# Will this change to a Trainium2 kernel pass its check?

The kernel runs 3 model parts in a row (sdxl, openelm, qwen317) on the 8 cores of one Trainium2 chip. It is written with Tile and Bass and kept as a source tree under src/, which a build step joins into one file. The check builds it, runs it in the instruction-level simulator with the race detector on, and compares the outputs with a reference. The source before the change passes.

## The change

~~~diff
--- a/src/common/consts.py
+++ b/src/common/consts.py
@@ -30,7 +30,8 @@
         nc.vector.tensor_scalar_mul(weigh[:, n, :], k.sums[32], twice[:, n : n + 1])
 def moves(k):
     nc, ident = k.nc, k.ident[:]
-    k.spread, own, halves = k.tile("spread"), k.tile("s_own_rows"), k.tile("o_halves")
+    k.spread, k.ident32, own, halves = k.tile("spread"), k.tile("ident32"), k.tile("s_own_rows"), k.tile("o_halves")
+    nc.scalar.copy(k.ident32[:], ident)
     for t in (k.spread[:], own[:], halves[0:64]):
         nc.gpsimd.memset(t, 0.0)
     rows = ident.rearrange("p (j h r q) -> p r j h q", j=2, h=2, r=2)
--- a/src/common/exchange.py
+++ b/src/common/exchange.py
@@ -4,18 +4,21 @@
 GROUPS = [list(range(CORES))]
 class Exchange:
     def __init__(self, k):
-        self.k, self.block, self.cc, self.sems, self.flying, self.arrivals = k, None, None, {}, [], []
+        self.k, self.block, self.cc, self.sems, self.flying, self.sent, self.arrivals = k, None, None, {}, [], {}, []
     def open(self, names, sends):
         self.close()
         tiles = [self.k.tile(n) for n in names if ":" not in n]
         self.block = self.k.tc.collective(replica_groups=GROUPS, shared_outs=[t[:] for t in tiles], sems=len(names) + sends)
         self.cc = self.block.__enter__()
         self.sems, self.local = dict(zip(names, self.cc.sems)), list(self.cc.sems[len(names) :])
-    def settle(self):
-        for name, local, inc, src in self.flying:
+    def settle(self, count=None):
+        now, self.flying = (self.flying, []) if count is None else (self.flying[:count], self.flying[count:])
+        for name, local, inc, src in now:
             assert self.k.arena.regions[name].last >= self.k.arena.now, f"{name} is gone, its packets may not be"
-            self.cc.wait_inc(local, inc, acquire_for_writing=[src], block_collective=True)
-        self.flying = []
+            self.sent[local] = self.cc.wait_inc(local, inc, acquire_for_writing=[src], block_collective=True)
+    def gates(self):
+        waits, self.arrivals = self.arrivals, []
+        return [self.sent.get(local, arrival) for local, arrival in waits], [arrival for _, arrival in waits]
     def close(self):
         if self.block is not None:
             self.settle()
@@ -30,7 +33,7 @@
         self.flying.append((source, local, local_inc, src))
         arrival = self.cc.wait_inc(self.sems[name], inc, acquire=[dst])
         if critical:
-            self.arrivals.append(arrival)
+            self.arrivals.append((local, arrival))
     def gather(self, name, src, pattern, dst=None, critical=True):
         self._broadcast(name, src, dst, critical, repeat=pattern)
     def scatter(self, name, src, pattern, dst=None, critical=True):
--- a/src/common/norms.py
+++ b/src/common/norms.py
@@ -22,11 +22,14 @@
         nc.vector.tensor_scalar(out=out, in0=x, scalar1=ps[:, 0:1], scalar2=rstd, op0=ALU.subtract, op1=ALU.mult)
     if meanwhile:
         meanwhile()
-def rms_split(k, out, x, eps, width, parts, tag, gain=None, meanwhile=None):
+def rms_split(k, out, x, eps, width, parts, tag, gain=None, copy=None, meanwhile=None):
     nc, s, sq = k.nc, k.tile(f"{tag}_small"), k.tile(f"{tag}_sq")
     ps, rstd = k.bank("stat", [128, 1]), s[:, 4:5]
     for n, (sums, cols) in enumerate(parts):
         nc.scalar.activation(sq[:, cols], x[:, cols], ACT.Square, accum_out=s[:, n : n + 1])
+    if copy is not None:
+        nc.vector.tensor_copy(copy, x)
+        x = copy
     for n, (sums, cols) in enumerate(parts):
         nc.tensor.matmul(ps[:], sums, s[:, n : n + 1], start=n == 0, stop=n == len(parts) - 1)
     nc.vector.tensor_scalar(out=rstd, in0=ps[:], scalar1=1.0 / width, scalar2=eps, op0=ALU.mult, op1=ALU.add)
--- a/src/common/stream.py
+++ b/src/common/stream.py
@@ -7,9 +7,8 @@
     def __init__(self, k, loads, depth=8):
         self.k, self.todo, self.count, self.gates, self.small = k, list(loads), 0, [], []
         self.sems = [k.tc.alloc_semaphore(f"stream{n}") for n in range(depth)]
-    def gate(self, arrivals):
-        self.gates = [inst.ins for inst in arrivals]
-        arrivals.clear()
+    def gate(self, gates):
+        self.gates = gates
     def start(self, small=3):
         k, (name, parts) = self.k, self.todo.pop(0)
         tile, sem = k.tile(name), self.sems[self.count % len(self.sems)]
@@ -18,8 +17,9 @@
         with k.tc.tile_critical(name=f"load_{name}", done={(sem, 16 * len(pieces)): [tile]}) as section:
             for part, src in pieces:
                 k.nc.sync.dma_start(out=part, in_=src).then_inc(sem, 16)
-        for inst in self.gates:
-            after(k.tc, section, inst, "the stream pauses for an exchange")
+        for inst in self.gates[0] if self.gates else ():
+            after(k.tc, section, inst.ins, "the stream pauses for an exchange")
+        self.gates = self.gates[-1:]
         for _ in range(min(small, len(self.small))):
             self.small.pop(0)()
     def flush(self):
--- a/src/openelm/attn.py
+++ b/src/openelm/attn.py
@@ -48,11 +48,11 @@
             nc.tensor.matmul(out[32 * j : 32 * j + 32, :], mT[:, t, :], rhs, start=False, stop=t == 5)
     h2 = k.tile("o_h2")
     rms_split(k, h2[:], out[:], cfg.EPS, cfg.WIDTH, [(k.sums[32], slice(0, cfg.PIECE))], "o_rms2", k.tile("o_row_g_m")[:], meanwhile=lambda: k.filler.take(1))
-    k.exchange.settle()
     src = turned(k, strides(h2, 3))[:].rearrange("p m (j h q) -> p m j h q", j=4, h=2)
     for half in range(2):
         hT = k.tile(f"o_h2T{half}")
         k.copy("va"[half], hT[:].rearrange("p (m j) q -> p m j q", m=3), src[:, :, :, half, :])
         k.exchange.gather(f"o_h2T_all{half}", hT[:].rearrange("p n q -> p (n q)"), "R p c -> S p R c", critical=half == 0)
+    k.exchange.settle()
     nc.scalar.copy(k.tile("o_x1")[:], out[:])
 
--- a/src/openelm/ffn.py
+++ b/src/openelm/ffn.py
@@ -23,10 +23,13 @@
 def send_parts(k, half):
     part = k.tile(f"o_part{half}")
     k.exchange.scatter(f"o_part_all{half}", part[:], "R (S q) j c -> S (j q) R c", dst=k.tile(f"o_part_all{half}")[0:64, :, :], critical=half == 0)
-def total(k, half, group):
-    ps, got = k.bank(group, [P, cfg.PIECE]), k.tile(f"o_part_all{half}")
-    chain(k.nc, ps[:], ((k.tile("o_halves")[0:64, half, :], got[0:64, r, :]) for r in range(8)))
-    k.nc.vector.tensor_add(k.tile(f"o_y{half}")[:], ps[:], k.tile("o_x1")[:])
+def begin(k, group):
+    ps = k.bank(group, [P, cfg.PIECE])
+    k.nc.tensor.matmul(ps[:], k.ident32[:], k.tile("o_x1")[:], start=True, stop=False)
+    return ps
+def total(k, half, ps):
+    got = k.tile(f"o_part_all{half}")
+    chain(k.nc, ps[:], ((k.tile("o_halves")[0:64, half, :], got[0:64, r, :]) for r in range(8)), first=False)
 def store(k, half, engine="s"):
     every, rows = k.tile(f"o_y_all{half}"), k.outs[1].rearrange("(h s q) n -> h q s n", h=2, s=8)
     for j in range(4):
--- a/src/openelm/qkv.py
+++ b/src/openelm/qkv.py
@@ -40,6 +40,7 @@
     nc.scalar.activation(k.tile("o_small")[:, 7:8], k.minus_half[:], ACT.Exp)
     nc.vector.tensor_reduce(out=k.tile("o_qk_small")[:, 0:3], in_=sq[:, 0:3, :], axis=X, op=ALU.add)
     rotate(k, ps, slice(0, 3))
+    k.exchange.settle()
     k.filler.take(2)
     pq = k.bank("tr", [P, 3, P], BF16)
     for h in range(3):
--- a/src/qwen317/inputs.py
+++ b/src/qwen317/inputs.py
@@ -21,10 +21,10 @@
     for n, ((to, frm, count), _) in enumerate(moves()):
         assert n or (to, count) == (0, cfg.PIECE)
         k.nc.tensor.matmul(ps[:, to : to + count], k.tile("q_place")[:, n, :], y[:, frm : frm + count], start=n == 0, stop=False)
-def run(k):
+def run(k, total):
     nc, y, h, w = k.nc, k.tile("o_y0"), k.tile("q_h"), k.tile("q_weigh")
     parts = [(w[:, 0, :], slice(0, 128)), (w[:, 1, :], slice(128, 384))]
-    rms_split(k, h[:], y[:], cfg.EPS, cfg.WIDTH, parts, "q_rms", meanwhile=lambda: k.filler.take(1))
+    rms_split(k, h[:], total[:], cfg.EPS, cfg.WIDTH, parts, "q_rms", copy=y[:], meanwhile=lambda: k.filler.take(1))
     hT, ps, gain = k.tile("q_hT"), turned(k, [*strides(h, 3), h[:, 0:P]]), column(k, "qwen317_g_m", "vectors3").rearrange("p (m j) -> p m j", j=5)
     src = ps[:].rearrange("p m (j n) -> p m j n", j=4)
     out = hT[:, 0:12, :].rearrange("p (m j) q -> p m j q", m=3)
--- a/src/schedule.py
+++ b/src/schedule.py
@@ -31,7 +31,7 @@
     k.arena.now = AT[stage]
     k.stream.pump()
 def resume(k, stage):
-    k.stream.gate(k.exchange.arrivals)
+    k.stream.gate(k.exchange.gates())
     at(k, stage)
 def sdxl(k):
     load.columns(k)
@@ -96,7 +96,6 @@
     o_inputs.run(k)
     at(k, "o_qkv")
     o_qkv.run(k)
-    k.exchange.settle()
     at(k, "o_kv")
     o_qkv.share_kv(k)
     resume(k, "o_attn")
@@ -110,15 +109,17 @@
     ffn.send_out(k, 1)
     o_ffn.critical(k, 0, "mm")
     ffn.send_parts(k, 0)
-    k.stream.gate(k.exchange.arrivals)
+    k.exchange.settle(1)
+    k.stream.gate(k.exchange.gates())
     k.filler.add(o_ffn.background(k, 1, "bg"))
     k.filler.take(8)
+    y1 = o_ffn.begin(k, "wide")
     at(k, "o_red0")
+    o_ffn.total(k, 0, y1)
+    at(k, "q_in")
+    q_inputs.run(k, y1)
     k.exchange.settle()
-    o_ffn.total(k, 0, "wide")
-    at(k, "q_in")
-    q_inputs.run(k)
-    k.stream.gate(k.exchange.arrivals)
+    k.stream.gate(k.exchange.gates())
     ffn.reduce(k, 0, ffn.begin(k, 0, "wide"))
     k.filler.drain()
     k.exchange.open(["q_part_all", "q_part_all:1", *LAST], sends=2)
@@ -127,7 +128,9 @@
     k.arena.set_banks(tr=(0, 1), mm=(2, 3, 6, 7), bg=(4, 5), wide=(0, 1), warm=(4,))
     q_ffn.run(k, lambda: (ffn.send_out(k, 0), k.exchange.to_first("o_y_all0", k.tile("o_y0")[:])))
     y2 = q_ffn.begin(k)
-    o_ffn.total(k, 1, "bg")
+    y1 = o_ffn.begin(k, "bg")
+    o_ffn.total(k, 1, y1)
+    k.nc.vector.tensor_copy(k.tile("o_y1")[:], y1[:])
     warm(k, 12)
     k.exchange.to_first("o_y_all1", k.tile("o_y1")[:])
     for par in (1, 0):
--- a/src/sdxl/ffn.py
+++ b/src/sdxl/ffn.py
@@ -18,6 +18,7 @@
         k.nc.vector.tensor_mul(view(tmp[:, :, 0:n]), turn[:, :, halves_of, par, :], view(gain))
         k.nc.vector.tensor_add(own[:], tmp[:, :, 0:n], bias)
         k.exchange.gather(f"s_h3T_all{name}", own[:].rearrange("p k n -> p (k n)"), "R p c -> S p R c", critical=par == 1)
+    k.exchange.settle()
 def hidden(k, par, half=None):
     hT = k.tile("s_h3T_all0" if half is None else f"s_h3T_all1{half}")
     lo, tokens = (0, 256) if half is None else (128 * half, 128)
@@ -35,8 +36,8 @@
     names = ["s_h3T_all10", "s_h3T_all11", "s_hid1", *(f"s_w{n}{j}" for n in ("gate", "up", "down") for j in range(2))]
     steps = [(hidden(k, 1, half), [(k.tile(f"s_part1{half}"), down(k, 1, half))]) for half in range(2)]
     pipeline.mlp(k, banks, [k.tile(n) for n in names], k.tile("s_hid1"), [k.tile(f"s_act{n}") for n in range(5)], steps)
+    send_parts(k, 1)
     k.exchange.settle()
-    send_parts(k, 1)
 def send_parts(k, par):
     for half, name in enumerate((f"s_part_all{par}", f"s_part_all{par}:1")):
         dst = k.tile(f"s_part_all{par}")[64 * half : 64 * half + 64, :, :]
--- a/src/sdxl/plan.py
+++ b/src/sdxl/plan.py
@@ -21,6 +21,7 @@
     region("bias_rows", [3, 1280], BF16, "start", "q_in"),
     region("group_sums", [2, 128], F32, "start", "end"),
     region("sums_tmp", [64], F32, "start", "start"),
+    region("ident32", [128], F32, "start", "q_ffn"),
     region("spread", [4, 128], F32, "start", "q_in"),
 ]
 SMALL = [
--- a/src/sdxl/selfattn.py
+++ b/src/sdxl/selfattn.py
@@ -80,4 +80,5 @@
     products(k, 1, (0, 1))
     products(k, 1, (2, 3))
     send(k, 1)
+    k.exchange.settle()
 
~~~

## Review

The diff reworks when Exchange.settle waits, and its new gates returns gates from a dictionary named sent, so the first place to read is src/common/exchange.py. How are sources acquired for writing, which semaphores are cleared or reused, and what do close and to_first do with the flying list and the arrivals?

~~~text
$ cat -n src/common/exchange.py | sed -n '1,60p'
1	from concourse import mybir
2	from concourse.replica_groups import get_cc_xor_peer_info
3	from src.common.core import CORES
4	GROUPS = [list(range(CORES))]
5	class Exchange:
6	    def __init__(self, k):
7	        self.k, self.block, self.cc, self.sems, self.flying, self.arrivals = k, None, None, {}, [], []
8	    def open(self, names, sends):
9	        self.close()
10	        tiles = [self.k.tile(n) for n in names if ":" not in n]
11	        self.block = self.k.tc.collective(replica_groups=GROUPS, shared_outs=[t[:] for t in tiles], sems=len(names) + sends)
12	        self.cc = self.block.__enter__()
13	        self.sems, self.local = dict(zip(names, self.cc.sems)), list(self.cc.sems[len(names) :])
14	    def settle(self):
15	        for name, local, inc, src in self.flying:
16	            assert self.k.arena.regions[name].last >= self.k.arena.now, f"{name} is gone, its packets may not be"
17	            self.cc.wait_inc(local, inc, acquire_for_writing=[src], block_collective=True)
18	        self.flying = []
19	    def close(self):
20	        if self.block is not None:
21	            self.settle()
22	            self.block.__exit__(None, None, None)
23	            self.block = None
24	    def _broadcast(self, name, src, dst, critical, **form):
25	        dst, local = self.k.tile(name)[:] if dst is None else dst, self.local.pop()
26	        inc = self.cc.remote_dma_broadcast_einops(dst, src, remote_sem=self.sems[name], local_sem=local, **form)
27	        self._announce(name, inc, local, self.k.nc.gpsimd.remote_dma_broadcast_local_sem_inc, src, dst, critical)
28	    def _announce(self, name, inc, local, local_inc, src, dst, critical=True):
29	        source = next(n for n, t in self.k.tiles.items() if t.tensor.name == src.tensor.name)
30	        self.flying.append((source, local, local_inc, src))
31	        arrival = self.cc.wait_inc(self.sems[name], inc, acquire=[dst])
32	        if critical:
33	            self.arrivals.append(arrival)
34	    def gather(self, name, src, pattern, dst=None, critical=True):
35	        self._broadcast(name, src, dst, critical, repeat=pattern)
36	    def scatter(self, name, src, pattern, dst=None, critical=True):
37	        self._broadcast(name, src, dst, critical, rearrange=pattern)
38	    def swap(self, name, src):
39	        dst, sem, local = self.k.tile(name)[:], self.sems[name], self.local.pop()
40	        for arm in self.k.tc.SwitchCoreId([mybir.EngineType.Pool], n=128):
41	            peer = get_cc_xor_peer_info(arm.logical, 1)
42	            engines = bin(peer.peer_dma_mask).count("1")
43	            self.cc.remote_dma(dst, src, remote_sem=sem, local_sem=local, pid=peer.peer_pid, routing_id=peer.peer_routing_id, dma_engine_mask=peer.peer_dma_mask)
44	        self._announce(name, engines, local, engines, src, dst)
45	    def to_first(self, name, src):
46	        dst, sem = self.k.tile(name), self.sems[name]
47	        for arm in self.k.tc.SwitchCoreId([mybir.EngineType.Pool], n=128):
48	            rank = arm.logical % CORES
49	            if rank:
50	                peer = get_cc_xor_peer_info(arm.logical, rank)
51	                self.cc.remote_dma(dst[:, rank, :], src, remote_sem=sem, pid=peer.peer_pid, routing_id=peer.peer_routing_id, dma_engine_mask=peer.peer_dma_mask)
52	            else:
53	                peers = [get_cc_xor_peer_info(arm.logical + r, r) for r in range(1, CORES)]
54	                self.k.nc.gpsimd.tensor_copy(dst[:, 0, :], src)
55	                self.cc.wait_inc(sem, sum(bin(p.peer_dma_mask).count("1") for p in peers), acquire=[dst[:]])
~~~

The exchange file shows one local semaphore per gather, scatter or swap and none in to_first, a wait with acquire_for_writing per source in settle, and close always settling; clearing is not shown there. From the hunks of src/schedule.py: in which order do stages, settles, gates and opens run, and which banks are set when the new accumulations begin?

~~~text
$ cat -n src/schedule.py | sed -n '1,80p'
1	from src.common import consts, vectors
2	from src.common.arena import Arena
3	from src.common.core import Core
4	from src.common.exchange import Exchange
5	from src.common.order import Filler, warm
6	from src.common.pipeline import Sems
7	from src.common.stages import AT
8	from src.common.stream import Stream
9	from src.openelm import attn as o_attn
10	from src.openelm import ffn as o_ffn
11	from src.openelm import inputs as o_inputs
12	from src.openelm import load as o_load
13	from src.openelm import plan as o_plan
14	from src.openelm import qkv as o_qkv
15	from src.qwen317 import ffn as q_ffn
16	from src.qwen317 import inputs as q_inputs
17	from src.qwen317 import load as q_load
18	from src.qwen317 import plan as q_plan
19	from src.sdxl import ckv, crossattn, ffn, ln1, load, oproj, qkv, selfattn
20	from src.sdxl import config as cfg
21	from src.sdxl.plan import REGIONS
22	LOADS = [
23	    "s_wk", "s_wv", "s_wq", "s_mem", "s_wckv", "s_wo",
24	    *[f"s_w{n}{j}{part}" for n in ("cq", "co") for part in range(2) for j in range(2)],
25	    *[f"s_w{n}{j}" for n in ("gate", "up", "down") for j in range(2)],
26	    "o_wq0", "o_wq1", "o_wkv", "o_wo0", "o_wo1", "o_wo2", *[f"o_w{n}{c}" for n in ("gate", "up", "down") for c in range(2)],
27	    *[f"q_wgate{j}" for j in range(6)], *[f"q_wup{j}" for j in range(6)], *[f"q_wdown{m}" for m in range(6)],
28	]
29	LAST = ["s_y_all0", "o_y_all0", "o_y_all1", "q_y_all"]
30	def at(k, stage):
31	    k.arena.now = AT[stage]
32	    k.stream.pump()
33	def resume(k, stage):
34	    k.stream.gate(k.exchange.arrivals)
35	    at(k, stage)
36	def sdxl(k):
37	    load.columns(k)
38	    k.find_index()
39	    load.x_tiles(k)
40	    consts.early(k, cfg.EPS)
41	    qkv.prepare(k)
42	    load.pad(k)
43	    k.exchange.open(["s_kv_peer", "s_op_all", "s_op_all:1", "s_ckv_all"], sends=4)
44	    consts.moves(k)
45	    consts.sums(k)
46	    small = vectors.load(k) + load.own_rows(k)
47	    k.later = o_load.rope_inputs(k) + o_load.mask_inputs(k) + o_load.gains(k)
48	    k.nc.gpsimd.tensor_copy(k.tile("s_cols32")[:], k.tile("s_cols")[:])
49	    k.stream.pump(until="s_wq")
50	    k.stream.small = small
51	    k.arena.set_banks(tr=(0, 1, 6, 7), warm=(5,))
52	    at(k, "s_ln1")
53	    k.stream.flush()
54	    warm(k, 16)
55	    ln1.run(k)
56	    at(k, "s_qkv")
57	    k.arena.set_banks(tr=(0, 1), mm=(2, 3, 4, 5), acc=(6, 7), stat=(7,), row=(2, 3, 4, 5), wide_row=(2, 4), warm=(6,))
58	    qkv.run(k)
59	    at(k, "s_attn")
60	    selfattn.attend(k)
61	    k.arena.now = AT["s_ckv"]
62	    ckv.project(k)
63	    x1 = oproj.begin(k)
64	    o_load.rope(k)
65	    o_load.mask(k)
66	    q_inputs.place(k)
67	    warm(k, 8)
68	    resume(k, "s_oproj")
69	    oproj.self_out(k, x1)
70	    h3T, h2T = ["s_h3T_all10", "s_h3T_all11", "s_h3T_all0"], ["o_h2T_all0", "o_h2T_all1"]
71	    k.exchange.open([*h3T, "s_part_all1", "s_part_all1:1", "o_kvT_all", *h2T], sends=8)
72	    at(k, "s_cq")
73	    crossattn.queries(k)
74	    at(k, "s_cattn")
75	    crossattn.attend(k)
76	    at(k, "s_co")
77	    oproj.cross_out(k)
78	    at(k, "s_ln3")
79	    ffn.norm_and_gather(k)
80	    resume(k, "s_ffn1")
~~~

The printed lines 1 to 80 cover the first half of the schedule and its bank sets up to s_ffn1, so the bank question for the new accumulations is still open. What do the lines after 80 show of bank sets, settles, gates, opens and stage order around o_red0, q_in and the two totals?

~~~text
$ cat -n src/schedule.py | sed -n '81,160p'
81	    k.arena.set_banks(tr=(0, 1), mm=(4, 5, 2, 3), wide=(6,), stat=(7,), warm=(7,))
82	    y1 = ffn.begin(k, 1, "wide")
83	    warm(k, 12)
84	    ffn.critical(k, "mm")
85	    resume(k, "s_red1")
86	    k.arena.set_banks(tr=(0, 1), mm=(2, 3, 6), bg=(4, 5), wide=(6, 3), acc=(7,), stat=(7,), warm=(7,))
87	    k.filler.add(ffn.background(k, 0, "bg"))
88	    k.filler.take(4)
89	    warm(k, 2)
90	    ffn.reduce(k, 1, y1)
91	def openelm(k):
92	    k.arena.now = AT["o_in"]
93	    o_load.pad(k)
94	    k.stream.pump()
95	    k.nc.gpsimd.memset(k.tile("o_V")[:, :, :, 64:65], 1.0)
96	    o_inputs.run(k)
97	    at(k, "o_qkv")
98	    o_qkv.run(k)
99	    k.exchange.settle()
100	    at(k, "o_kv")
101	    o_qkv.share_kv(k)
102	    resume(k, "o_attn")
103	    o_attn.attend(k)
104	    at(k, "o_wo")
105	    o_attn.project(k)
106	    k.filler.drain()
107	    warm(k, 14)
108	    resume(k, "o_ffn0")
109	    k.exchange.open(["o_part_all0", "o_part_all1", "q_hT_all", "s_part_all0", "s_part_all0:1", "s_y_all1"], sends=5)
110	    ffn.send_out(k, 1)
111	    o_ffn.critical(k, 0, "mm")
112	    ffn.send_parts(k, 0)
113	    k.stream.gate(k.exchange.arrivals)
114	    k.filler.add(o_ffn.background(k, 1, "bg"))
115	    k.filler.take(8)
116	    at(k, "o_red0")
117	    k.exchange.settle()
118	    o_ffn.total(k, 0, "wide")
119	    at(k, "q_in")
120	    q_inputs.run(k)
121	    k.stream.gate(k.exchange.arrivals)
122	    ffn.reduce(k, 0, ffn.begin(k, 0, "wide"))
123	    k.filler.drain()
124	    k.exchange.open(["q_part_all", "q_part_all:1", *LAST], sends=2)
125	def qwen(k):
126	    at(k, "q_ffn")
127	    k.arena.set_banks(tr=(0, 1), mm=(2, 3, 6, 7), bg=(4, 5), wide=(0, 1), warm=(4,))
128	    q_ffn.run(k, lambda: (ffn.send_out(k, 0), k.exchange.to_first("o_y_all0", k.tile("o_y0")[:])))
129	    y2 = q_ffn.begin(k)
130	    o_ffn.total(k, 1, "bg")
131	    warm(k, 12)
132	    k.exchange.to_first("o_y_all1", k.tile("o_y1")[:])
133	    for par in (1, 0):
134	        ffn.store(k, par)
135	    o_ffn.store(k, 0)
136	    o_ffn.store(k, 1, "a")
137	    at(k, "q_out")
138	    q_ffn.finish(k, y2)
139	    q_ffn.store(k)
140	def run_all(tc, ins, outs):
141	    k = Core(tc, ins, outs)
142	    with tc.sbuf_pool(name="arena", bufs=1) as sbuf, tc.psum_pool(name="banks", bufs=1) as psum, tc.manual_schedule():
143	        k.arena = Arena(sbuf, psum, REGIONS + o_plan.REGIONS + q_plan.REGIONS)
144	        loads = {**load.weights(k), **o_load.weights(k), **q_load.weights(k)}
145	        k.stream = Stream(k, [(name, loads[name]) for name in LOADS])
146	        k.exchange, k.filler, k.sems = Exchange(k), Filler(), Sems(k)
147	        sdxl(k)
148	        openelm(k)
149	        qwen(k)
150	        k.exchange.close()
~~~

Lines 110 to 124 and the hunks of the diff show settle leaving o_red0 for a place behind q_in. The assert on line 16 of exchange.py needs source regions alive at every new settle. Which tiles are sent, and from which calls, across src/?

~~~text
$ grep -rnE 'exchange\.|def send|ident32|set_banks|\bat\(k|arena\.now' src
src/sdxl/selfattn.py:47:def send(k, par):
src/sdxl/selfattn.py:50:    k.exchange.scatter(name, k.tile(f"s_op{par}")[:], "R (S q) j c -> S (j q) R c", dst=dst)
src/sdxl/selfattn.py:75:    k.exchange.settle()
src/sdxl/ckv.py:18:    k.exchange.gather("s_ckv_all", own[:].rearrange("p t c -> p (t c)"), "R p c -> S p R c", dst=k.tile("s_ckv_all")[:].rearrange("p r t c -> p r (t c)"), critical=False)
src/sdxl/ffn.py:20:        k.exchange.gather(f"s_h3T_all{name}", own[:].rearrange("p k n -> p (k n)"), "R p c -> S p R c", critical=par == 1)
src/sdxl/ffn.py:38:    k.exchange.settle()
src/sdxl/ffn.py:40:def send_parts(k, par):
src/sdxl/ffn.py:43:        k.exchange.scatter(name, k.tile(f"s_part{par}{half}")[:], "R (S q) j c -> S (j q) R c", dst=dst, critical=par == 1)
src/sdxl/ffn.py:55:def send_out(k, par):
src/sdxl/ffn.py:56:    k.exchange.to_first(f"s_y_all{par}", k.tile(f"s_y{par}")[:])
src/sdxl/qkv.py:27:    k.exchange.swap("s_kv_peer", kv[:])
src/sdxl/qkv.py:28:    k.exchange.arrivals.clear()
src/qwen317/inputs.py:34:    k.exchange.gather("q_hT_all", hT[:].rearrange("p n q -> p (n q)"), "R p c -> S p R c")
src/qwen317/ffn.py:24:        k.exchange.scatter(name, src, "R (S q) j c -> S (j q) R c", dst=k.tile("q_part_all")[64 * n : 64 * n + 64, :, :])
src/qwen317/ffn.py:33:    k.exchange.to_first("q_y_all", y[:])
src/schedule.py:30:def at(k, stage):
src/schedule.py:31:    k.arena.now = AT[stage]
src/schedule.py:34:    k.stream.gate(k.exchange.arrivals)
src/schedule.py:35:    at(k, stage)
src/schedule.py:43:    k.exchange.open(["s_kv_peer", "s_op_all", "s_op_all:1", "s_ckv_all"], sends=4)
src/schedule.py:51:    k.arena.set_banks(tr=(0, 1, 6, 7), warm=(5,))
src/schedule.py:52:    at(k, "s_ln1")
src/schedule.py:56:    at(k, "s_qkv")
src/schedule.py:57:    k.arena.set_banks(tr=(0, 1), mm=(2, 3, 4, 5), acc=(6, 7), stat=(7,), row=(2, 3, 4, 5), wide_row=(2, 4), warm=(6,))
src/schedule.py:59:    at(k, "s_attn")
src/schedule.py:61:    k.arena.now = AT["s_ckv"]
src/schedule.py:71:    k.exchange.open([*h3T, "s_part_all1", "s_part_all1:1", "o_kvT_all", *h2T], sends=8)
src/schedule.py:72:    at(k, "s_cq")
src/schedule.py:74:    at(k, "s_cattn")
src/schedule.py:76:    at(k, "s_co")
src/schedule.py:78:    at(k, "s_ln3")
src/schedule.py:81:    k.arena.set_banks(tr=(0, 1), mm=(4, 5, 2, 3), wide=(6,), stat=(7,), warm=(7,))
src/schedule.py:86:    k.arena.set_banks(tr=(0, 1), mm=(2, 3, 6), bg=(4, 5), wide=(6, 3), acc=(7,), stat=(7,), warm=(7,))
src/schedule.py:92:    k.arena.now = AT["o_in"]
src/schedule.py:97:    at(k, "o_qkv")
src/schedule.py:99:    k.exchange.settle()
src/schedule.py:100:    at(k, "o_kv")
src/schedule.py:104:    at(k, "o_wo")
src/schedule.py:109:    k.exchange.open(["o_part_all0", "o_part_all1", "q_hT_all", "s_part_all0", "s_part_all0:1", "s_y_all1"], sends=5)
src/schedule.py:113:    k.stream.gate(k.exchange.arrivals)
(59 lines in all)
~~~

Beside the list of sends, the regions that hold the sources decide the assert. Which stages bound the send sources, the accumulated tiles o_x1 and o_y0, and the regions that could overlap the new 512 byte region in the plans?

~~~text
$ grep -rnE 'region\("(s_kv|s_own|s_op|s_part|s_ckv|s_h3|s_send|s_x1|o_x1|o_y|o_part|o_kv|o_h2|q_hT|o_halves|q_h"|s_hid|s_attn|s_KV|q_place|q_weigh|o_K|s_K|s_V|s_at|s_x|o_small|sums|spread|group)|^STAGES|\bAT\b.*=' src
src/sdxl/plan.py:22:    region("group_sums", [2, 128], F32, "start", "end"),
src/sdxl/plan.py:23:    region("sums_tmp", [64], F32, "start", "start"),
src/sdxl/plan.py:24:    region("spread", [4, 128], F32, "start", "q_in"),
src/sdxl/plan.py:29:    region("s_xown", [1280], BF16, "start", "s_oproj"),
src/sdxl/plan.py:47:    region("s_kv", [1418], BF16, "start", "s_attn"),
src/sdxl/plan.py:48:    region("s_kv_peer", [1418], BF16, "start", "s_attn"),
src/sdxl/plan.py:56:    region("s_op_all", [8, 320], BF16, "start", "s_oproj"),
src/sdxl/plan.py:57:    region("s_own_rows", [2, 2, 128], BF16, "start", "s_oproj"),
src/sdxl/plan.py:59:    region("s_ckv", [2, 160], BF16, "s_ckv", "s_cq"),
src/sdxl/plan.py:60:    region("s_ckv_all", [8, 2, 160], BF16, "start", "s_cattn"),
src/sdxl/plan.py:63:    region("s_Vc", [20, 65], BF16, "s_cq", "s_cattn"),
src/sdxl/plan.py:79:    region("s_h3", [640], BF16, "s_ln3", "s_ln3"),
src/sdxl/plan.py:82:    region("s_h3T_all0", [8, 320], BF16, "s_oproj", "o_wo"),
src/sdxl/plan.py:84:    region("s_hid1", [5, 256], BF16, "s_ffn1", "s_ffn1"),
src/sdxl/plan.py:85:    region("s_hid0", [5, 256], BF16, "s_red1", "o_wo"),
src/sdxl/plan.py:87:    region("s_part_all1", [8, 320], BF16, "s_oproj", "s_red1"),
src/sdxl/plan.py:89:    region("s_part_all0", [8, 320], BF16, "o_ffn0", "q_in"),
src/qwen317/plan.py:6:    region("q_weigh", [2, 128], F32, "start", "q_in"),
src/qwen317/plan.py:12:    region("q_h", [384], BF16, "q_in", "q_in"),
src/qwen317/plan.py:13:    region("q_hT", [16, 16], BF16, "q_in", "q_ffn"),
src/qwen317/plan.py:14:    region("q_hT_all", [8, 256], BF16, "o_ffn0", "q_ffn"),
src/qwen317/plan.py:15:    region("q_place", [4, 128], BF16, "s_ckv", "q_ffn"),
src/common/stages.py:5:AT = {name: n for n, name in enumerate(ORDER)}
src/openelm/plan.py:13:    region("o_halves", [2, 128], BF16, "start", "q_ffn"),
src/openelm/plan.py:32:    region("o_kvT", [128], BF16, "o_kv", "o_wo"),
src/openelm/plan.py:33:    region("o_kvT_all", [8, 96], BF16, "s_oproj", "o_attn"),
src/openelm/plan.py:37:    region("o_small", [8], F32, "o_kv", "o_attn"),
src/openelm/plan.py:41:    region("o_h2", [384], BF16, "o_wo", "o_wo"),
src/openelm/plan.py:43:    region("o_x1", [384], F32, "o_wo", "q_ffn"),
src/openelm/plan.py:48:    region("o_part0", [4, 384], BF16, "o_ffn0", "o_red0"),
src/openelm/plan.py:49:    region("o_part1", [4, 384], BF16, "o_ffn0", "q_out"),
src/openelm/plan.py:51:    region("o_y0", [384], BF16, "o_red0", "q_out"),
src/openelm/plan.py:52:    region("o_y1", [384], BF16, "q_ffn", "end"),
~~~

The greps showed o_part0 ending at o_red0, o_x1 and o_halves at q_ffn, and s_kv at s_attn, but not the regions behind s_part00, s_part01 and the h3 sources. The moved settle now runs at q_in. What do the plan lines give as first and last stages of these sources, and what lies beside the new region?

~~~text
$ cat -n src/sdxl/plan.py | sed -n '10,89p'
10	    region("ones", [128], BF16, "start", "q_in"),
11	    region("ones32", [128], F32, "start", "s_ln3"),
12	    region("eps_row", [2], F32, "start", "s_ln3"),
13	    region("regroup", [64], BF16, "start", "s_oproj"),
14	    region("by_piece", [128], BF16, "start", "q_in"),
15	    region("vectors_rows", [128], BF16, "start", "s_ckv"),
16	    region("vectors3_rows", [384], BF16, "start", "s_ckv"),
17	    region("vectors5_rows", [640], BF16, "start", "s_ckv"),
18	    region("vectors", [11], F32, "s_attn", "q_in"),
19	    region("vectors3", [15], F32, "s_attn", "q_in"),
20	    region("vectors5", [40], F32, "s_attn", "s_ln3"),
21	    region("bias_rows", [3, 1280], BF16, "start", "q_in"),
22	    region("group_sums", [2, 128], F32, "start", "end"),
23	    region("sums_tmp", [64], F32, "start", "start"),
24	    region("spread", [4, 128], F32, "start", "q_in"),
25	]
26	SMALL = [
27	    region("s_cols", [2, 10], BF16, "start", "s_qkv"),
28	    region("s_cols32", [2, 10], F32, "start", "s_qkv"),
29	    region("s_xown", [1280], BF16, "start", "s_oproj"),
30	]
31	WEIGHTS = [
32	    *[region(f"s_w{n}", [10, 320], BF16, "start", "s_qkv") for n in "qkv"],
33	    region("s_mem", [2048], BF16, "start", "s_ckv"),
34	    region("s_wckv", [2, 16, 160], BF16, "start", "s_ckv"),
35	    region("s_wo", [3, 1280], BF16, "start", "s_attn", "s_attn"),
36	    *[region(f"s_wcq{j}{part}", [2 + part, 1280], BF16, "start", "s_cq", "s_attn") for j in range(2) for part in range(2)],
37	    *[region(f"s_wco{j}{part}", [2 + part, 1280], BF16, "s_attn", "s_co", "s_oproj") for j in range(2) for part in range(2)],
38	    *[region(f"s_w{n}{j}", [5, 640], BF16, "s_oproj", "o_wo") for n in ("gate", "up") for j in range(2)],
39	    *[region(f"s_wdown{n}", [3 - n, 1280], BF16, "s_cq", "o_wo") for n in range(2)],
40	]
41	WORK = [
42	    *[region(f"s_xt{t}", [1280], BF16, "start", "s_ln1") for t in range(2)],
43	    *[region(f"s_xn{t}", [1280], BF16, "s_ln1", "s_ln1") for t in range(2)],
44	    *[region(f"s_ln1_small{t}", [32], F32, "s_ln1", "s_ln1") for t in range(2)],
45	    region("s_hT", [10, 256], BF16, "s_ln1", "s_qkv"),
46	    region("s_QT", [3, 256], BF16, "s_qkv", "s_attn"),
47	    region("s_kv", [1418], BF16, "start", "s_attn"),
48	    region("s_kv_peer", [1418], BF16, "start", "s_attn"),
49	    *[region(f"s_P{n}", [512], BF16, "s_attn", "s_attn") for n in range(4)],
50	    *[region(f"s_PT{n}", [4, 128], BF16, "s_attn", "s_attn") for n in range(4)],
51	    region("s_nmax", [10], F32, "s_attn", "s_attn"),
52	    region("s_rec", [10], F32, "s_attn", "s_attn"),
53	    region("s_mix", [2, 320], BF16, "s_attn", "s_attn"),
54	    *[region(f"s_mixT{par}", [3, 128], BF16, "s_attn", "s_attn") for par in range(2)],
55	    *[region(f"s_op{par}", [4, 320], BF16, "s_attn", "s_oproj") for par in range(2)],
56	    region("s_op_all", [8, 320], BF16, "start", "s_oproj"),
57	    region("s_own_rows", [2, 2, 128], BF16, "start", "s_oproj"),
58	    region("s_memT", [16, 128], BF16, "s_attn", "s_ckv"),
59	    region("s_ckv", [2, 160], BF16, "s_ckv", "s_cq"),
60	    region("s_ckv_all", [8, 2, 160], BF16, "start", "s_cattn"),
61	    *[region(f"s_c{n}", [1280], BF16, "s_cq", "s_cq") for n in "kv"],
62	    region("s_kcT", [10, 128], BF16, "s_cq", "s_cattn"),
63	    region("s_Vc", [20, 65], BF16, "s_cq", "s_cattn"),
64	    *[region(f"s_x{n}", [640], F32, a, b) for n, a, b in ((1, "s_oproj", "s_co"), (2, "s_co", "q_in"))],
65	    region("s_ln2_small", [32], F32, "s_oproj", "s_oproj"),
66	    region("s_h2", [640], BF16, "s_oproj", "s_oproj"),
67	    region("s_h2T", [5, 128], BF16, "s_oproj", "s_cq"),
68	    region("s_qc", [640], BF16, "s_cq", "s_cq"),
69	    region("s_qcT", [5, 128], BF16, "s_cq", "s_cattn"),
70	    region("s_cmax", [10], F32, "s_cattn", "s_cattn"),
71	    region("s_crec", [10], F32, "s_cattn", "s_cattn"),
72	    region("s_Pc", [10, 128], BF16, "s_cattn", "s_cattn"),
73	    region("s_PcT", [10, 128], BF16, "s_cattn", "s_cattn"),
74	    region("s_mixc", [640], BF16, "s_cattn", "s_cattn"),
75	    region("s_mixcT", [5, 128], BF16, "s_cattn", "s_co"),
76	    region("s_ln2_t", [5, 128], F32, "s_oproj", "s_oproj"),
77	    region("s_ln3_t", [10, 32], F32, "s_ln3", "s_ln3"),
78	    region("s_ln3_small", [32], F32, "s_ln3", "s_ln3"),
79	    region("s_h3", [640], BF16, "s_ln3", "s_ln3"),
80	    *[region(f"s_h3T{n}", [10, 32 if n == "0" else 16], BF16, "s_ln3", "s_red1") for n in ("10", "11", "0")],
81	    *[region(f"s_h3T_all1{half}", [8, 160], BF16, "s_oproj", "s_ffn1") for half in range(2)],
82	    region("s_h3T_all0", [8, 320], BF16, "s_oproj", "o_wo"),
83	    *[region(f"s_act{n}", [256], BF16, "s_ffn1", "o_wo") for n in range(5)],
84	    region("s_hid1", [5, 256], BF16, "s_ffn1", "s_ffn1"),
85	    region("s_hid0", [5, 256], BF16, "s_red1", "o_wo"),
86	    *[region(f"s_part1{half}", [4, 320], BF16, "s_ffn1", "o_qkv") for half in range(2)],
87	    region("s_part_all1", [8, 320], BF16, "s_oproj", "s_red1"),
88	    *[region(f"s_part0{half}", [4, 320], BF16, "s_red1", "q_in") for half in range(2)],
89	    region("s_part_all0", [8, 320], BF16, "o_ffn0", "q_in"),
~~~

The list of sends shows swap in src/sdxl/qkv.py and arrivals cleared there; the arena decides placement and bank rotation for the new early accumulation. How does the arena place regions, check capacity and hand out a bank, and how do chain, after and turned work?

~~~text
$ grep -rnE '^|x' src/common/arena.py
1:from concourse import mybir
2:from src.common.stages import ORDER
3:SBUF_BYTES = 191 * 1024
4:BANKS = 8
5:BANK_BYTES = 2048
6:SIZES = {mybir.dt.float32: 4, mybir.dt.bfloat16: 2}
7:class Region:
8:    def __init__(self, name, shape, dtype, first, last, load=None):
9:        self.name, self.shape, self.dtype, self.first, self.last, self.offset = name, shape, dtype, first, last, None
10:        self.load = first if load is None else load
11:        size = SIZES[dtype]
12:        for n in shape[1:]:
13:            size *= n
14:        self.bytes = -(-size // 32) * 32
15:    def meets(self, other):
16:        return self.first <= other.last and other.first <= self.last
17:WEIGHTS = [(1, 1), (1, 0.5), (0.5, 0.5), (2, 1), (1, 2), (0, 1), (1, 0), (0.25, 0.5), (0.5, 1)]
18:def pack(regions, capacity=SBUF_BYTES):
19:    for n, (a, b) in enumerate(WEIGHTS):
20:        try:
21:            return place(sorted(regions, key=lambda r: -(r.bytes**a) * (r.last - r.first + 1) ** b), capacity)
22:        except MemoryError as e:
23:            if n == len(WEIGHTS) - 1:
24:                raise e
25:def place(regions, capacity):
26:    placed = []
27:    for r in regions:
28:        busy = sorted((o.offset, o.offset + o.bytes) for o in placed if o.meets(r))
29:        at = 0
30:        for lo, hi in busy:
31:            if at + r.bytes <= lo:
32:                break
33:            at = max(at, hi)
34:        if at + r.bytes > capacity:
35:            raise MemoryError(f"no room for {r.name} ({r.bytes} bytes, stages {r.first} to {r.last}) at {at}")
36:        r.offset = at
37:        placed.append(r)
38:    return {r.name: r for r in regions}
39:class Arena:
40:    def __init__(self, sbuf, psum, regions):
(56 lines in all)
~~~

The plan gives s_part00 and s_part01 until q_in, s_op0 and s_op1 until s_oproj, s_h3T until s_red1, and s_part10, s_part11 until o_qkv, so those assertions hold. Capacity is 191 KiB. The diff stores the result of wait_inc under a local semaphore: what does wait_inc return, and where is block_collective handled?

~~~text
$ grep -rnE 'def wait_inc|block_collective|acquire_for_writing|class Semaphore|def collective|def tile_critical|def add_dep|def __hash__|def __eq__' lib/concourse
(library or docs, not printed)
~~~

Besides wait_inc, the order of sends in flight decides whether settle(1) covers o_part0, whose region ends at o_red0. In src/openelm/ffn.py, named by a hunk, where is part 0 sent, who writes and reads it afterwards, and which bank does chain use?

~~~text
$ cat -n src/openelm/ffn.py | sed -n '1,50p'
1	from src.common import mlp, pipeline
2	from src.common.core import ACT, P
3	from src.common.linear import chain
4	from src.openelm import config as cfg
5	def parts(k, half):
6	    hT, hid, part = k.tile(f"o_h2T_all{half}"), k.tile(f"o_hid{half}"), k.tile(f"o_part{half}")
7	    rhs = lambda n: hT[:, :, 16 * n : 16 * n + 16]
8	    weight = lambda i, n, cols: k.tile(f"o_w{('gate', 'up')[i]}{n % 4 // 2}")[:, n % 2, n // 4, cols]
9	    down = lambda c, mt: k.tile(f"o_wdown{mt // 2}")[:, mt % 2, cfg.PIECE * c : cfg.PIECE * (c + 1)]
10	    acts = [k.tile(f"o_act{n}") for n in range(4)]
11	    first = (hid, P, cfg.KT, rhs, weight, cfg.MTS, ACT.Silu, acts)
12	    return first, ([part[:, j, :] for j in range(4)], lambda mt: hid[:, mt, :], down, 4, cfg.PIECE)
13	def critical(k, half, banks):
14	    first, second = parts(k, half)
15	    reads = [k.tile(n) for n in (f"o_h2T_all{half}", f"o_hid{half}", *(f"o_w{n}{j}" for n in ("gate", "up", "down") for j in range(2)))]
16	    pipeline.mlp(k, banks, reads, first[0], first[7], [(first, [(k.tile(f"o_part{half}"), second)])])
17	    send_parts(k, half)
18	def background(k, half, banks):
19	    first, second = parts(k, half)
20	    yield from mlp.hidden(k, banks, *first)
21	    yield from mlp.down(k, banks, *second)
22	    send_parts(k, half)
23	def send_parts(k, half):
24	    part = k.tile(f"o_part{half}")
25	    k.exchange.scatter(f"o_part_all{half}", part[:], "R (S q) j c -> S (j q) R c", dst=k.tile(f"o_part_all{half}")[0:64, :, :], critical=half == 0)
26	def total(k, half, group):
27	    ps, got = k.bank(group, [P, cfg.PIECE]), k.tile(f"o_part_all{half}")
28	    chain(k.nc, ps[:], ((k.tile("o_halves")[0:64, half, :], got[0:64, r, :]) for r in range(8)))
29	    k.nc.vector.tensor_add(k.tile(f"o_y{half}")[:], ps[:], k.tile("o_x1")[:])
30	def store(k, half, engine="s"):
31	    every, rows = k.tile(f"o_y_all{half}"), k.outs[1].rearrange("(h s q) n -> h q s n", h=2, s=8)
32	    for j in range(4):
33	        at = 32 * j + 16 * half
34	        k.store(rows[half, :, :, j * cfg.PIECE : (j + 1) * cfg.PIECE], every[at : at + 16, :, :], engine)
~~~

The new gates are ordered by after, and total calls chain with first=False; both come from src/common. How do after, chain, the bank allocator, warm, turned and the filler behave, and does chain accept the argument first?

~~~text
$ grep -rnE '^(def|class|    def) |first|add_dep|self\.next|banks|self\.turn|% len|return|start=|depend|self\.ident|ident =' src/common
src/common/arena.py:7:class Region:
src/common/arena.py:8:    def __init__(self, name, shape, dtype, first, last, load=None):
src/common/arena.py:9:        self.name, self.shape, self.dtype, self.first, self.last, self.offset = name, shape, dtype, first, last, None
src/common/arena.py:10:        self.load = first if load is None else load
src/common/arena.py:15:    def meets(self, other):
src/common/arena.py:16:        return self.first <= other.last and other.first <= self.last
src/common/arena.py:18:def pack(regions, capacity=SBUF_BYTES):
src/common/arena.py:21:            return place(sorted(regions, key=lambda r: -(r.bytes**a) * (r.last - r.first + 1) ** b), capacity)
src/common/arena.py:25:def place(regions, capacity):
src/common/arena.py:35:            raise MemoryError(f"no room for {r.name} ({r.bytes} bytes, stages {r.first} to {r.last}) at {at}")
src/common/arena.py:38:    return {r.name: r for r in regions}
src/common/arena.py:39:class Arena:
src/common/arena.py:40:    def __init__(self, sbuf, psum, regions):
src/common/arena.py:42:        self.banks, self.turn = {}, {}
src/common/arena.py:43:    def check(self, name):
src/common/arena.py:45:        assert r.first <= self.now <= r.last, f"{name} is planned for {ORDER[r.first]} to {ORDER[r.last]}, not {ORDER[self.now]}"
src/common/arena.py:46:    def tile(self, name):
src/common/arena.py:48:        return self.sbuf.tile(list(r.shape), r.dtype, name=name, offset=r.offset)
src/common/arena.py:49:    def set_banks(self, **groups):
src/common/arena.py:50:        self.banks, self.turn = groups, dict.fromkeys(groups, 0)
src/common/arena.py:51:    def bank(self, group, shape, dtype=mybir.dt.float32):
src/common/arena.py:52:        choice = self.banks[group]
src/common/arena.py:53:        first = choice[self.turn[group] % len(choice)]
src/common/arena.py:54:        self.turn[group] += 1
src/common/arena.py:56:        return self.psum.tile(list(shape), dtype, name=f"{group}_{self.serial}", offset=first * BANK_BYTES)
src/common/core.py:8:class Core:
src/common/core.py:9:    def __init__(self, tc, ins, outs):
src/common/core.py:12:    def tile(self, name):
src/common/core.py:16:        return self.tiles[name]
src/common/core.py:17:    def bank(self, group, shape, dtype=F32):
src/common/core.py:18:        return self.arena.bank(group, shape, dtype)
src/common/core.py:19:    def find_index(self):
src/common/core.py:21:    def store(self, out, in_, engine="s"):
src/common/core.py:24:    def copy(self, engine, out, in_):
src/common/core.py:25:        return (self.nc.scalar.copy if engine == "a" else self.nc.vector.tensor_copy)(out, in_)
src/common/stream.py:2:def by_block(out, src):
src/common/stream.py:4:        return [(out, src)]
src/common/stream.py:5:    return [(out[:, m], src[:, m]) for m in range(src.shape[1])]
src/common/stream.py:6:class Stream:
src/common/stream.py:7:    def __init__(self, k, loads, depth=8):
(150 lines in all)
~~~

The greps pointed to lib/concourse/tile.py:607-746 and lib/concourse/open_sends.py:656. The listings of src/openelm/ffn.py and src/schedule.py show that flying[0] is o_part0, sent in critical before the sdxl parts. The printed lines did not show chain or after. What rule do these lines of tile.py give for sends left open on a slot, and what does wait_inc do with them?

~~~text
$ cat -n lib/concourse/tile.py | sed -n '632,711p'
(library or docs, not printed)
~~~

tile.py:632-711 asks for an executed wait for everything sent on a local slot before the next REBASE and says SwitchCoreId adds none, though a tc.If that sends inside its arm does; hashing of the handle and the return of wait_inc were not shown. Does chain accept first, what does after do, which banks do q_inputs and turned take, and is float32 identity accumulation already used?

~~~text
$ grep -rnE 'def chain|def after|first=|start=|def turned|k\.ident\b|self\.ident\b|\.bank\("(wide|stat|tr|bg|acc)|bank\(group|wait_for|add_dep|chain\(' src
src/sdxl/selfattn.py:16:            nc.tensor.matmul(s[:, half * 256 : half * 256 + 256], q, keys(k.tile(kv))[rows, m, :], start=True, stop=True)
src/sdxl/selfattn.py:23:    p, pT, ps = k.tile(f"s_P{u % 4}"), k.tile(f"s_PT{u % 4}"), k.bank("tr", [P, 4, P], BF16)
src/sdxl/selfattn.py:25:        k.nc.tensor.transpose(ps[:, kt, :], p[:, kt * P : (kt + 1) * P], k.ident[:])
src/sdxl/selfattn.py:32:        k.nc.tensor.matmul(outs[par][:, h, :], pT[:, kt, :], V[:, kt % 2, h, :], start=kt == 0, stop=kt == 3)
src/sdxl/selfattn.py:39:    mix, ps = k.tile("s_mix"), k.bank("tr", [P, 3, P], BF16)
src/sdxl/selfattn.py:41:        k.nc.tensor.transpose(ps[:, kt, :], mix[:, par, at : at + P], k.ident[:])
src/sdxl/selfattn.py:57:    outs = [k.bank("acc", [P, 5, 65]) for _ in range(2)]
src/sdxl/ckv.py:7:        ps = k.bank("tr", [P, 4, P], BF16)
src/sdxl/ckv.py:10:            k.nc.tensor.transpose(ps[:, n, :], mem[:, kt : kt + 16 * (P - 1) + 1 : 16], k.ident[:])
src/sdxl/ckv.py:15:    chain(nc, ps[:], ((memT[:, kt, :], w[:, :, kt, :]) for kt in range(cfg.SRC_KT)))
src/sdxl/ckv.py:28:    ps, lo = k.bank("tr", [P, 5, P], BF16), 5 * half
src/sdxl/ckv.py:30:        k.nc.tensor.transpose(ps[:, t, :], k.tile("s_ck")[:, (lo + t) * P : (lo + t + 1) * P], k.ident[:])
src/sdxl/crossattn.py:18:    view = k.bank("wide_row", [P, 2, 512])[:].rearrange("p a (m q) -> p (a m) q", q=P)
src/sdxl/crossattn.py:22:            nc.tensor.matmul(view[cols, m, :], qcT[rows, m, cols], kcT[rows, 5 * j + m, :], start=True, stop=True)
src/sdxl/crossattn.py:28:    nc, pc, pcT, tr = k.nc, k.tile("s_Pc"), k.tile("s_PcT"), k.bank("tr", [P, 5, P], BF16)
src/sdxl/crossattn.py:30:        nc.tensor.transpose(tr[:, m, :], pc[:, 5 * s + m, :], k.ident[:])
src/sdxl/crossattn.py:33:    nc, pcT, V, ps = k.nc, k.tile("s_PcT"), k.tile("s_Vc"), k.bank("acc", [P, 5, 65])
src/sdxl/crossattn.py:37:            nc.tensor.matmul(ps[cols, m, :], pcT[:, 5 * s + m, cols], V[:, 10 * j + 2 * m + s, :], start=True, stop=True)
src/sdxl/ffn.py:45:    ps, x2, row = k.bank(group, [P, cfg.QUARTER]), k.tile("s_x2"), bias_row(k, "sdxl_b_down")
src/sdxl/ffn.py:47:        k.nc.tensor.matmul(ps[:], k.spread[:, 2 * par + jj, :], x2[:, jj * 320 : (jj + 1) * 320], start=jj == 0, stop=False)
src/sdxl/ffn.py:49:        k.nc.tensor.matmul(ps[32 * j4 : 32 * j4 + 32, :], k.ones[0:1, 0:32], row[:, j4 * 320 : (j4 + 1) * 320], start=False, stop=False)
src/sdxl/ffn.py:53:    chain(k.nc, ps[:], ((k.by_piece[:], got[:, r, :]) for r in range(8)), first=False)
src/sdxl/qkv.py:17:        chain(nc, ps[:rows, :], ((w[:, kt, cols], hT[:, kt, :]) for kt in range(cfg.KT)))
src/sdxl/qkv.py:25:        chain(nc, ps[:], ((hT[:, kt, t * P : (t + 1) * P], wv[:, kt, :]) for kt in range(cfg.KT)))
src/sdxl/ln1.py:17:        ps = k.bank("tr", [P, 256], BF16)
src/sdxl/ln1.py:20:            nc.tensor.transpose(ps[:, t * P : (t + 1) * P], src[:, kt : kt + 10 * (P - 1) + 1 : 10], k.ident[:])
src/sdxl/oproj.py:18:        chain(nc, out, ((place[:, r % 2, c, :], got[:, r, :]) for r in range(8)), first=False)
src/qwen317/inputs.py:18:            k.nc.gpsimd.tensor_copy(k.tile("q_place")[:, n, 16 * to : 16 * to + 16], k.ident[:, 32 * frm : 32 * frm + 16])
src/qwen317/inputs.py:23:        k.nc.tensor.matmul(ps[:, to : to + count], k.tile("q_place")[:, n, :], y[:, frm : frm + count], start=n == 0, stop=False)
src/qwen317/ffn.py:26:    ps = k.bank("wide", [P, cfg.PIECE])
src/qwen317/ffn.py:31:    chain(nc, ps[:], ((k.ident[:], got[:, r, :]) for r in range(8)), first=False)
src/common/core.py:18:        return self.arena.bank(group, shape, dtype)
src/common/mlp.py:7:        chain(nc, gate[:], ((weight(0, n, slice(at, at + P)), rhs(n)) for n in range(kts)))
src/common/mlp.py:14:        chain(nc, up[:], ((weight(1, n, slice(at, at + P)), rhs(n)) for n in range(kts)))
src/common/mlp.py:23:        chain(k.nc, ps[:], ((lhs(mt), rhs(c, mt)) for mt in range(mts)))
src/common/order.py:20:        k.nc.tensor.matmul(ps[:, 0:cols], k.ident[:], k.zeros[:, 0:cols], start=True, stop=True)
src/common/order.py:21:def after(tc, later, earlier, reason):
src/common/rows.py:18:                k.nc.tensor.matmul(ps[64 * j : 64 * j + 64, :], left, rhs, start=i == 0 and more != "rest", stop=i == len(steps) - 1 and more != "first")
src/common/rows.py:19:def turned(k, columns):
src/common/rows.py:20:    ps = k.bank("tr", [P, len(columns), P], BF16)
(86 lines in all)
~~~

The last grep shows chain called with first=False in sdxl/ffn.py:53, and float32 spread times float32 x2 on line 47 there, so the new identity product has a precedent. The body of after and the hashing of the handle used as dictionary key were not shown. Does the changed kernel pass the check?

## Verdict

1. The change moves settle calls, gates loads on send completions and adds x1 in PSUM through ident32.
2. Source lifetime: exchange.py:16 asserts last >= now. flying[0] at settle(1) is o_part0 (openelm/ffn.py:17, schedule.py:111-112), whose region ends at o_red0; it settles before that stage. The others, s_part00 and s_part01, last until q_in (sdxl/plan.py:88), q_hT until q_ffn, o_part1 until q_out. s_op lasts until s_oproj, s_h3T until s_red1, s_part1 until o_qkv, o_kvT until o_wo. This weighs most, and the assertions hold.
3. Open sends: tile.py:655-664 requires an executed wait for everything sent on a local slot before the next REBASE; SwitchCoreId adds none, though a tc.If that sends inside its arm does. close still settles everything (exchange.py:19-21), and local.pop gives each gather, scatter or swap its own slot; to_first takes none.
4. Gates: a send that is not settled yet falls back to its arrival unless a handle repeats from an older block. A stale entry would likely only order a load after an old wait. The first load no longer waits for the arrival; Tile's memory tracking likely suffices. Open: the body of after, the hashing of the handle.
5. Banks: wide turns stay in order; o_ffn.begin, then ffn.begin. turned uses tr (0, 1), stat is 7, bg 4 and 5 (schedule.py:86), so y1 in 6 or 3 is untouched until read.
6. ident32, o_x1 and o_halves live until q_ffn. Both identity operands are float32, as in sdxl/ffn.py:47. y0 remains bfloat16 through copy.
7. Open: whether 512 more bytes pack within 191 KiB; likely yes.

Forecast: passes.

## The check

~~~text
tile_stack_sdxl_openelm_qwen317.py: 37 modules, 1586 lines
Relative error of output 0 in the simulator: 5.028e-03
Relative error of output 1 in the simulator: 6.243e-03
Relative error of output 2 in the simulator: 7.350e-03
1 passed
~~~

## What the pass rests on

The check passed, so the pass shows no fault in waits or memory. The trace weighed most on o_part0, whose region ends at o_red0 (openelm/plan.py:48), while the full settle now runs at q_in. Does the kernel still build when settle takes zero entries before o_red0?

settle(1) executes the wait for flying[0], the send of o_part0, while the stage is still o_ffn0. The region of o_part0 ends at o_red0, and later stages may reuse its bytes. With settle(0) the entry stays in flying, and the next full settle comes at stage q_in, after q_inputs.run. There the assertion in Exchange.settle should find that the last stage of o_part0 lies before the current stage, so the build should refuse the kernel before the simulator runs.

~~~diff
--- a/src/schedule.py
+++ b/src/schedule.py
@@ -109,7 +109,7 @@
     ffn.send_out(k, 1)
     o_ffn.critical(k, 0, "mm")
     ffn.send_parts(k, 0)
-    k.exchange.settle(1)
+    k.exchange.settle(0)
     k.stream.gate(k.exchange.gates())
     k.filler.add(o_ffn.background(k, 1, "bg"))
     k.filler.take(8)
~~~

Refused at the build: an AssertionError from Exchange.settle with the text "o_part0 is gone, its packets may not be", raised from the settle behind q_inputs.run in openelm. The 8 cores never run.

~~~text
tile_stack_sdxl_openelm_qwen317.py: 37 modules, 1586 lines
src/main.py:8: in tile_stack_sdxl_openelm_qwen317_kernel
src/schedule.py:151: in schedule__run_all
src/schedule.py:121: in schedule__openelm
src/common/exchange.py:17: in settle
E   AssertionError: o_part0 is gone, its packets may not be
1 failed
~~~

## Why

In src/schedule.py the full settle moves from stage o_red0 to q_in, behind q_inputs.run, while src/openelm/plan.py ends o_part0 at o_red0. The new settle(1), still in stage o_ffn0, takes the first entry of flying, the send of o_part0. With settle(0) in its place, the assertion in Exchange.settle refused the build with "o_part0 is gone", raised from the settle at src/schedule.py:121. That run isolates the plan's lifetime check; it shows no overwritten bytes and does not test the ident32 product. In the source before the change and in the version that passed, o_part0 was settled no later than its last planned stage; the version that left it until q_in was refused.

Read before the verdict: src/common/exchange.py:1-60, src/schedule.py:1-80, src/schedule.py:81-160, src/sdxl/plan.py:10-89, src/openelm/ffn.py:1-50, lib/concourse/tile.py:632-711.
